# Will this change to a Trainium2 kernel pass its check?

The kernel runs 3 model parts in a row (gte, moonl, ernie) on the 8 cores of one Trainium2 chip. It is written with Tile and Bass and kept as a source tree under src/, which a build step joins into one file. The check builds it, runs it in the instruction-level simulator with the race detector on, and compares the outputs with a reference. The source before the change passes.

## The change

~~~diff
--- a/src/common/consts.py
+++ b/src/common/consts.py
@@ -1,11 +1,11 @@
 import numpy as np
 from src.common.arena import CONST, CONST_END, stack
 from src.common.isa import BF, F32, P
-from src.common.stream import load
 BIG = -float(2**100)
 ROWS = {"gte_g_a": (0, 6), "gte_b_a": (6, 6), "gte_g_m": (12, 6), "gte_b_m": (18, 6), "moonl_g_a": (24, 8), "moonl_g_m": (32, 8),
         "moonl_g_c": (40, 2), "ernie_g_a": (42, 8), "ernie_g_m": (50, 8)}
 NROWS = 58
+PARAMS = 13
 PLAN = stack(
     CONST, CONST_END,
     ("id_f", (P, P), F32), ("id", (P, P), BF), ("ones", (P, P), BF), ("mask_f", (P, P), F32), ("mask", (P, P), BF), ("swap_f", (P, P), F32),
@@ -32,11 +32,14 @@
         pair = "o (%s d) -> o x h d"
         nc.scalar.dma_start(row[:, 0:128].rearrange(pair % "x h", h=2, x=2), bias[:, 0:128].rearrange(pair % "h x", h=2, x=2)).then_inc(s.par_in, 16)
         nc.scalar.dma_start(row[:, 128:192], bias[:, 128:192]).then_inc(s.par_in, 16)
-def sp_loads(k):
-    c, ins = k.c, k.ins
-    out = [load(f"par{j % 3}", c.par_rows[row : row + n, :], ins[name][:].rearrange("(t p) -> t p", p=P)) for j, (name, (row, n)) in enumerate(ROWS.items())]
-    out += [load("ecs", c.ecs_rows[:, 64 * j : 64 * j + 64], ins[f"ernie_{n}"][:, :]) for j, n in enumerate(("cos", "sin"))]
-    return out + [load(n, getattr(c, n)[:], k.tables[n][:, :]) for n in ("mask_f", "swap_f")]
+def pool_loads(k):
+    c, ins, s = k.c, k.ins, k.s
+    moves = [(c.par_rows[row : row + n, :], ins[name][:].rearrange("(t p) -> t p", p=P)) for name, (row, n) in ROWS.items()]
+    moves += [(c.ecs_rows[:, 64 * j : 64 * j + 64], ins[f"ernie_{n}"][:, :]) for j, n in enumerate(("cos", "sin"))]
+    moves += [(getattr(c, n)[:], k.tables[n][:, :]) for n in ("mask_f", "swap_f")]
+    for dst, src in moves:
+        k.nc.gpsimd.dma_start(dst, src).then_inc(s.prm, 16)
+    assert len(moves) == PARAMS
 def pool(k):
     nc, c, s = k.nc, k.c, k.s
     nc.gpsimd.memset(c.zero[:], 0.0)
--- a/src/common/params.py
+++ b/src/common/params.py
@@ -1,9 +1,7 @@
-from src.common.consts import NROWS
-from src.common.stream import landed
+from src.common.consts import NROWS, PARAMS
 def pe(k):
     pe, c, s = k.nc.tensor, k.c, k.s
-    for j in range(3):
-        landed(k, pe, f"par{j}")
+    pe.wait_ge(s.prm, 16 * PARAMS)
     pe.wait_ge(s.dg, 8)
     pe.transpose(k.bank.bf(2, NROWS), c.par_rows[:], c.id[:NROWS, :NROWS]).then_inc(s.pcp, 1)
     pe.wait_ge(s.pcd, 1)
@@ -12,9 +10,8 @@
     last.then_inc(s.pcp, 1)
 def dve(k):
     dve, c, s = k.nc.vector, k.c, k.s
-    landed(k, dve, "ecs")
+    dve.wait_ge(s.prm, 16 * PARAMS)
     dve.tensor_copy(c.ecs_rep[:], c.ecs_rows[:].rearrange("p (j e) -> p j e", j=2).unsqueeze(3).to_broadcast([1, 2, 64, 2])).then_inc(s.pcd, 1)
-    landed(k, dve, "mask_f")
     dve.tensor_copy(c.mask[:], c.mask_f[:]).then_inc(s.pcd, 1)
     dve.wait_ge(s.pcp, 1)
     dve.tensor_copy(c.par[:], k.bank.bf(2, NROWS)).then_inc(s.pcd, 1)
--- a/src/common/sems.py
+++ b/src/common/sems.py
@@ -1,7 +1,7 @@
 from types import SimpleNamespace
 RING = 12
 NAMES = (
-    "boot", "par_in", "par", "cs4", "wh", "xp", "xt_d", "xt_a", "csp", "tab", "own", "ones", "pcp", "pcd",
+    "boot", "prm", "par_in", "par", "cs4", "wh", "xp", "xt_d", "xt_a", "csp", "tab", "own", "ones", "pcp", "pcd",
     "qk", "raw", "rp", "vp", "vv",
     "sm", "rd", "dg", "st", "p", "pv", "ls", "nm",
     "nz", "ns", "nc", "nq", "ng", "nl", "nr", "nt", "no",
--- a/src/gte/attn.py
+++ b/src/gte/attn.py
@@ -42,7 +42,6 @@
                            weights=lambda h, i: g.pT[:, h % 2, i, :], scale=SCALE, mx=g.mx, diag=g.diag, sums=sums, normal=normal)
 def pe(k, a):
     k.nc.tensor.wait_ge(k.s.rp, 30)
-    k.nc.tensor.wait_ge(k.s.own, 2)
     k.nc.tensor.wait_ge(k.s.vv, 3)
     k.nc.tensor.wait_ge(k.s.ones, 2)
     attention.pe(k, a)
--- a/src/gte/loads.py
+++ b/src/gte/loads.py
@@ -11,10 +11,11 @@
         out.append(load(f"w{n}", getattr(g, f"w{n}")[:], ins[f"gte_w_{n}"][:, :].rearrange("(p t) n -> p t n", p=128)))
     return out + [load("bv", g.bv[:], ins["gte_b_v"][:].partition_broadcast(128))]
 def own(k):
-    g, ins = k.g, k.ins
-    x = ins["gte_x"][:, :].rearrange("(j r) d -> r j d", r=8)[bass.ds(k.pid, 1)]
-    out = [load("xo", g.xo[0:64, :], x[:, 16:80, :].squeeze(0)), load("xo", g.xo[64:80, :], x[:, 0:16, :].squeeze(0))]
-    wo = ins["gte_w_o"][:, :].rearrange("(g x) d -> x g d", x=192)
+    g, x = k.g, k.ins["gte_x"][:, :].rearrange("(j r) d -> r j d", r=8)[bass.ds(k.pid, 1)]
+    return [load("xo", g.xo[0:64, :], x[:, 16:80, :].squeeze(0)), load("xo", g.xo[64:80, :], x[:, 0:16, :].squeeze(0))]
+def out_w(k):
+    g, wo = k.g, k.ins["gte_w_o"][:, :].rearrange("(g x) d -> x g d", x=192)
+    out = []
     for j in range(0, 4, 2):
         out += [load("gwo", g.woA[:, j : j + 2], wo[0:128, j : j + 2]), load("gwo", g.woB[64:128, j : j + 2], wo[128:192, j : j + 2])]
     return out
--- a/src/gte/turn.py
+++ b/src/gte/turn.py
@@ -39,9 +39,9 @@
 def pe_own(k):
     pe, g, s = k.nc.tensor, k.g, k.s
     landed(k, pe, "xo")
-    pe.wait_ge(s.vv, 3)
+    pe.wait_ge(s.dg, 8)
     for t in range(6):
-        last = pe.transpose(k.bank.bf(3, 480)[:, 80 * t : 80 * t + 80], g.xo[:, t * 128 : t * 128 + 128], k.c.id[:80, :80])
+        last = pe.transpose(k.bank.bf(1, 480)[:, 80 * t : 80 * t + 80], g.xo[:, t * 128 : t * 128 + 128], k.c.id[:80, :80])
     last.then_inc(s.own, 1)
 def evacuate(k, engine_copy, engine, n, sem):
     engine.wait_ge(k.s.xp, n + 1)
@@ -72,7 +72,7 @@
     table(k, nc.scalar.copy, nc.scalar, 1, k.g.sinT)
 def act_own(k):
     k.nc.scalar.wait_ge(k.s.own, 1)
-    k.nc.scalar.copy(k.g.xoT[:].rearrange("p t n -> p (t n)"), k.bank.bf(3, 480)).then_inc(k.s.own, 1)
+    k.nc.scalar.copy(k.g.xoT[:].rearrange("p t n -> p (t n)"), k.bank.bf(1, 480)).then_inc(k.s.own, 1)
 def pool(k):
     nc, g, s = k.nc, k.g, k.s
     rows = lambda j: g.cs4[:, :, j].rearrange("p t (h d) -> p t h d", h=4)
--- a/src/schedule.py
+++ b/src/schedule.py
@@ -31,7 +31,7 @@
     land = [(k.g.land0, 12, 80), (k.m.land1, 16, 64)]
     clear = [stream.load("land", dst[:].rearrange("p r n -> p (r n)").rearrange("p (x n) -> p x n", n=512),
                          k.c.zero[:rows].unsqueeze(1).to_broadcast([rows, n, 512])) for dst, n, rows in land]
-    items = g_loads.gate_w(k) + m_loads.queries(k) + [gate(s.ones, 1)] + clear
+    items = g_loads.own(k) + m_loads.queries(k) + [gate(s.ones, 1)] + clear
     items += [gate(s.nm, 3)] + g_loads.up_w(k)
     items += [gate(s.no, 1)] + g_loads.down_w(k) + m_loads.latent(k) + m_loads.out_w(k)[:4]
     items += [gate(s.pt, 1), gate(s.up, 4)] + m_loads.out_w(k)[4:] + m_loads.gate_w(k)
@@ -42,13 +42,12 @@
     return items
 def sp(k):
     nc, s = k.nc, k.s
-    first = g_loads.inputs(k)
+    first = g_loads.inputs(k) + g_loads.out_w(k) + g_loads.gate_w(k)
     stream.issue(k, first, window=sems.RING)
     k.pid = nc.sync.partition_id()
-    small, rest = g_loads.own(k) + consts.sp_loads(k), loads(k)
-    k.at = stream.places(first + small + rest)
-    stream.issue(k, small, len(first), window=sems.RING)
-    stream.issue(k, rest, len(first + small))
+    rest = loads(k)
+    k.at = stream.places(first + rest)
+    stream.issue(k, rest, len(first))
     for arrived, n, done in ((s.l0, 2, s.done0), (s.l1, 4, s.done1)):
         nc.sync.wait_ge(s.rw, n)
         nc.sync.wait_ge(arrived, FIRST_GOT)
@@ -56,6 +55,7 @@
 def pool(k):
     nc, s = k.nc, k.s
     consts.pool(k)
+    consts.pool_loads(k)
     g_turn.pool(k)
     g_qkv.pool(k)
     g_attn.pool(k)
@@ -80,8 +80,8 @@
     k.pid_pe = k.nc.tensor.partition_id()
     g_turn.pe(k)
     g_qkv.pe(k)
+    g_attn.pe(k, k.ga)
     g_turn.pe_own(k)
-    g_attn.pe(k, k.ga)
     params.pe(k)
     g_oproj.pe(k)
     g_mlp.pe(k)
@@ -103,8 +103,8 @@
     k.nc.scalar.preload_act_table_set("natural_log_exp_and_others")
     g_turn.act(k)
     g_qkv.act(k)
+    attention.act(k, k.ga)
     g_turn.act_own(k)
-    attention.act(k, k.ga)
     g_oproj.act(k)
     g_mlp.act(k)
     m_inp.act(k)
~~~

## Review

The change moves parameter loads from the sync ring to the pool queue, moves the xo transpose to bank 1 after attention, and drops a wait. This read is to find the order of the sync engine and of pool in src/schedule.py.

~~~text
$ cat -n src/schedule.py | sed -n '1,80p'
1	from types import SimpleNamespace
2	from src.common import arena, attention, consts, params, sems, stream
3	from src.common.exchange import FIRST_GOT, SENT
4	from src.ernie import attn as e_attn
5	from src.ernie import keys as e_keys
6	from src.ernie import loads as e_loads
7	from src.ernie import mlp as e_mlp
8	from src.ernie import oproj as e_oproj
9	from src.ernie import plan as e_plan
10	from src.ernie import qkv as e_qkv
11	from src.gte import attn as g_attn
12	from src.gte import loads as g_loads
13	from src.gte import mlp as g_mlp
14	from src.gte import oproj as g_oproj
15	from src.gte import plan as g_plan
16	from src.gte import qkv as g_qkv
17	from src.gte import rows as g_rows
18	from src.gte import turn as g_turn
19	from src.moonl import attn as m_attn
20	from src.moonl import inp as m_inp
21	from src.moonl import lift as m_lift
22	from src.moonl import loads as m_loads
23	from src.moonl import mlp as m_mlp
24	from src.moonl import oproj as m_oproj
25	from src.moonl import plan as m_plan
26	from src.moonl import proj as m_proj
27	from src.moonl import reorder as m_reorder
28	from src.moonl import rows as m_rows
29	def loads(k):
30	    s, gate = k.s, stream.gate
31	    land = [(k.g.land0, 12, 80), (k.m.land1, 16, 64)]
32	    clear = [stream.load("land", dst[:].rearrange("p r n -> p (r n)").rearrange("p (x n) -> p x n", n=512),
33	                         k.c.zero[:rows].unsqueeze(1).to_broadcast([rows, n, 512])) for dst, n, rows in land]
34	    items = g_loads.gate_w(k) + m_loads.queries(k) + [gate(s.ones, 1)] + clear
35	    items += [gate(s.nm, 3)] + g_loads.up_w(k)
36	    items += [gate(s.no, 1)] + g_loads.down_w(k) + m_loads.latent(k) + m_loads.out_w(k)[:4]
37	    items += [gate(s.pt, 1), gate(s.up, 4)] + m_loads.out_w(k)[4:] + m_loads.gate_w(k)
38	    items += [gate(s.rq, 6), gate(s.qx, 1)] + m_loads.up_w(k)[:5]
39	    items += [gate(s.nm, 5)] + m_loads.up_w(k)[5:]
40	    items += [gate(s.no, 5)] + m_loads.down_w(k) + e_loads.keys(k)
41	    items += [gate(s.pt, 2)] + e_loads.proj(k) + e_loads.values(k) + e_loads.out_w(k) + e_loads.mlp_w(k)
42	    return items
43	def sp(k):
44	    nc, s = k.nc, k.s
45	    first = g_loads.inputs(k)
46	    stream.issue(k, first, window=sems.RING)
47	    k.pid = nc.sync.partition_id()
48	    small, rest = g_loads.own(k) + consts.sp_loads(k), loads(k)
49	    k.at = stream.places(first + small + rest)
50	    stream.issue(k, small, len(first), window=sems.RING)
51	    stream.issue(k, rest, len(first + small))
52	    for arrived, n, done in ((s.l0, 2, s.done0), (s.l1, 4, s.done1)):
53	        nc.sync.wait_ge(s.rw, n)
54	        nc.sync.wait_ge(arrived, FIRST_GOT)
55	        nc.sync.nop().then_inc(done, 1)
56	def pool(k):
57	    nc, s = k.nc, k.s
58	    consts.pool(k)
59	    g_turn.pool(k)
60	    g_qkv.pool(k)
61	    g_attn.pool(k)
62	    g_oproj.pool(k)
63	    m_inp.pool(k)
64	    for t in range(8):
65	        m_reorder.pool(k, t)
66	    g_mlp.pool(k)
67	    stream.landed(k, nc.gpsimd, "land")
68	    m_proj.pool(k)
69	    m_lift.pool(k)
70	    g_rows.pool(k)
71	    e_mlp.clear(k)
72	    m_attn.pool(k)
73	    m_oproj.pool(k)
74	    m_mlp.pool(k)
75	    e_oproj.pool(k)
76	    m_rows.pool(k)
77	    e_mlp.pool(k)
78	    nc.gpsimd.wait_ge(s.sent, 18 * SENT)
79	def pe(k):
80	    k.pid_pe = k.nc.tensor.partition_id()
~~~

The sync engine issues inputs, then own and the small parameters, then the gated list; pool starts with consts.pool. This read is to find what stream.issue, landed, places and window do with slots and waits.

~~~text
$ cat -n src/common/stream.py | sed -n '1,80p'
1	from src.common.sems import RING
2	WINDOW = 4
3	def load(name, dst, src):
4	    return (name, dst, src)
5	def gate(sem, count):
6	    return (None, sem, count)
7	def places(items):
8	    at = {}
9	    for i, (name, _, _) in enumerate(x for x in items if x[0]):
10	        at.setdefault(name, []).append(i)
11	    return at
12	def issue(k, items, i=0, window=WINDOW):
13	    sp, ring = k.nc.sync, k.s.ring
14	    for name, a, b in items:
15	        if name is None:
16	            sp.wait_ge(a, b)
17	            continue
18	        for j in (i - RING, i - window):
19	            if j >= 0 and (j == i - window or window < RING):
20	                sp.wait_ge(ring[j % RING], 16 * (j // RING + 1))
21	        sp.dma_start(a, b).then_inc(ring[i % RING], 16)
22	        i += 1
23	def landed(k, engine, name):
24	    for i in k.at[name][-RING:]:
25	        engine.wait_ge(k.s.ring[i % RING], 16 * (i // RING + 1))
26	def rows(name, dst, src, tiles, step):
27	    view = src[:, :].rearrange("(t p) n -> p t n", p=128)
28	    return [load(name, dst[:, t : min(t + step, tiles)], view[:, t : min(t + step, tiles)]) for t in range(0, tiles, step)]
~~~

The order of pe and act after line 80 was not shown. This read is to find which work stands before and after pe_own, act_own and params on each engine.

~~~text
$ cat -n src/schedule.py | sed -n '79,158p'
79	def pe(k):
80	    k.pid_pe = k.nc.tensor.partition_id()
81	    g_turn.pe(k)
82	    g_qkv.pe(k)
83	    g_turn.pe_own(k)
84	    g_attn.pe(k, k.ga)
85	    params.pe(k)
86	    g_oproj.pe(k)
87	    g_mlp.pe(k)
88	    m_inp.pe(k)
89	    m_proj.pe(k)
90	    g_rows.pe(k)
91	    m_lift.pe(k)
92	    m_attn.pe(k, k.ma)
93	    m_oproj.pe(k)
94	    m_mlp.pe(k, lambda g: [e_keys.pe(k, n) for n in range(3 * g, 3 * g + 3)])
95	    e_qkv.pe(k)
96	    e_attn.pe(k)
97	    m_rows.pe(k)
98	    e_oproj.pe(k)
99	    e_mlp.pe(k)
100	    e_mlp.finish_pe(k)
101	def act(k):
102	    consts.act_loads(k)
103	    k.nc.scalar.preload_act_table_set("natural_log_exp_and_others")
104	    g_turn.act(k)
105	    g_qkv.act(k)
106	    g_turn.act_own(k)
107	    attention.act(k, k.ga)
108	    g_oproj.act(k)
109	    g_mlp.act(k)
110	    m_inp.act(k)
111	    m_proj.act(k)
112	    m_lift.act(k)
113	    attention.act(k, k.ma)
114	    m_oproj.act(k)
115	    m_mlp.act(k, lambda g: [e_keys.take(k, n) for n in range(3 * g, 3 * g + 3) if n % 2])
116	    e_qkv.act(k)
117	    e_attn.act(k)
118	    e_oproj.act(k)
119	    e_mlp.act(k)
120	def dve(k):
121	    k.pid_dve = k.nc.vector.partition_id()
122	    g_turn.dve(k)
123	    g_qkv.dve(k)
124	    attention.dve(k, k.ga)
125	    params.dve(k)
126	    g_oproj.dve(k)
127	    g_mlp.dve(k, lambda g: [m_reorder.dve(k, t) for t in (2 * g, 2 * g + 1)])
128	    m_inp.dve(k)
129	    m_proj.dve(k)
130	    g_rows.dve(k)
131	    m_lift.dve(k)
132	    attention.dve(k, k.ma)
133	    m_oproj.dve(k)
134	    m_mlp.dve(k, lambda g: [e_keys.take(k, n) for n in range(3 * g, 3 * g + 3) if n % 2 == 0])
135	    e_qkv.dve(k)
136	    e_attn.dve(k)
137	    m_rows.dve(k)
138	    e_oproj.dve(k)
139	    e_mlp.dve(k)
140	    e_mlp.finish_dve(k)
141	def run(tc, ins, outs):
142	    nc = tc.nc
143	    k = SimpleNamespace(tc=tc, nc=nc, ins=ins, outs=outs, s=sems.make(tc), bank=arena.Banks(nc), tables=consts.tables(nc))
144	    k.c, k.g, k.m, k.e = (arena.place(nc, p) for p in (consts.PLAN, g_plan.PLAN, m_plan.PLAN, e_plan.PLAN))
145	    k.ga, k.ma = g_attn.describe(k), m_attn.describe(k)
146	    with tc.tile_critical(name="layers"):
147	        for program in (sp, pool, pe, act, dve):
148	            program(k)
149	    out = outs[0][:, :].rearrange("(j r) d -> j r d", r=8)
150	    nc.sync.dma_start(out[16:80], k.g.land0[0:64])
151	    nc.sync.dma_start(out[0:16], k.g.land0[64:80])
152	    nc.sync.dma_start(outs[1][:, :].rearrange("(i r) d -> i r d", r=8), k.m.land1[:])
153	    nc.sync.dma_start(outs[2][:, :], k.e.erows[:])
~~~

The change moves the consumer of xo and the bank of its transpose. This read is to find the banks and semaphores that src/gte/turn.py uses up to line 80.

~~~text
$ cat -n src/gte/turn.py | sed -n '1,80p'
1	from src.common.isa import ALU, spread
2	from src.common.stream import landed
3	from src.gte.loads import ORDER
4	def pieces(tile):
5	    t = (128 * tile - 128) % 640
6	    out, row = [], 0
7	    while row < 128:
8	        n = min(128 - row, 320 - (t + row) % 320)
9	        out.append((row, n, (t + row) // 320, (t + row) % 320 // 8))
10	        row += n
11	    return out
12	def place(engine_copy, dst, src, tile):
13	    for row, n, half, j in pieces(tile):
14	        out = dst[:, :, 320 * half : 320 * half + 320].rearrange("p t (r j) -> p t r j", r=8)[..., j : j + n // 8]
15	        last = engine_copy(out, src[:, :, row : row + n].rearrange("p t (j r) -> p t r j", r=8))
16	    return last
17	def x_bank(k, n):
18	    return k.bank.bf(n % 2, 768).rearrange("p (t n) -> p t n", t=6)
19	def table_bank(k, j):
20	    return k.bank.bf(2 + j, 640)
21	def pe(k):
22	    pe, g, s = k.nc.tensor, k.g, k.s
23	    pe.wait_ge(s.boot, 17)
24	    for n, tile in enumerate(ORDER):
25	        landed(k, pe, f"x{tile}")
26	        if n >= 2:
27	            pe.wait_ge(s.xt_a if n % 2 else s.xt_d, n // 2)
28	        for t in range(6):
29	            last = pe.transpose(x_bank(k, n)[:, t, :], g.x[:, tile, t::6], k.c.id[:])
30	        last.then_inc(s.xp, 1)
31	    pe.wait_ge(s.par_in, 64)
32	    pe.transpose(k.bank.bf(4, 2), k.c.b_rows[:, 0:128], k.c.id[:2, :2])
33	    pe.transpose(k.bank.bf(4, 2, rows=(0, 64), at=2), k.c.b_rows[:, 128:192], k.c.id[:2, :2]).then_inc(s.csp, 1)
34	    pe.wait_ge(s.cs4, 3)
35	    for j in range(2):
36	        for tile in range(5):
37	            last = pe.transpose(table_bank(k, j)[:, 128 * tile : 128 * tile + 128], g.cs4[:, tile, j, :], k.c.id[:])
38	        last.then_inc(s.csp, 1)
39	def pe_own(k):
40	    pe, g, s = k.nc.tensor, k.g, k.s
41	    landed(k, pe, "xo")
42	    pe.wait_ge(s.vv, 3)
43	    for t in range(6):
44	        last = pe.transpose(k.bank.bf(3, 480)[:, 80 * t : 80 * t + 80], g.xo[:, t * 128 : t * 128 + 128], k.c.id[:80, :80])
45	    last.then_inc(s.own, 1)
46	def evacuate(k, engine_copy, engine, n, sem):
47	    engine.wait_ge(k.s.xp, n + 1)
48	    place(engine_copy, k.g.xT[:], x_bank(k, n), ORDER[n]).then_inc(sem, 1)
49	def table(k, engine_copy, engine, j, dst):
50	    engine.wait_ge(k.s.csp, j + 2)
51	    for tile in range(5):
52	        last = place(engine_copy, dst[:].unsqueeze(1), table_bank(k, j)[:, 128 * tile : 128 * tile + 128].unsqueeze(1), tile)
53	    last.then_inc(k.s.tab, 1)
54	def dve(k):
55	    nc, c, s = k.nc, k.c, k.s
56	    nc.vector.wait_ge(s.boot, 16)
57	    nc.vector.tensor_copy(c.id[:], c.id_f[:]).then_inc(s.boot, 1)
58	    for j in range(2):
59	        for q in range(4):
60	            nc.vector.memset(c.pick[32 * q : 32 * q + 32, j : j + 1], float(q % 2 == j))
61	    for n in (0, 2):
62	        evacuate(k, nc.vector.tensor_copy, nc.vector, n, s.xt_d)
63	    nc.vector.wait_ge(s.csp, 1)
64	    nc.vector.tensor_copy(c.qkb[:, 0:2], k.bank.bf(4, 2))
65	    nc.vector.tensor_copy(c.qkb[0:64, 2:4], k.bank.bf(4, 2, rows=(0, 64), at=2)).then_inc(s.par, 1)
66	    evacuate(k, nc.vector.tensor_copy, nc.vector, 4, s.xt_d)
67	    table(k, nc.vector.tensor_copy, nc.vector, 0, k.g.cosT)
68	def act(k):
69	    nc, s = k.nc, k.s
70	    for n in (1, 3):
71	        evacuate(k, nc.scalar.copy, nc.scalar, n, s.xt_a)
72	    table(k, nc.scalar.copy, nc.scalar, 1, k.g.sinT)
73	def act_own(k):
74	    k.nc.scalar.wait_ge(k.s.own, 1)
75	    k.nc.scalar.copy(k.g.xoT[:].rearrange("p t n -> p (t n)"), k.bank.bf(3, 480)).then_inc(k.s.own, 1)
76	def pool(k):
77	    nc, g, s = k.nc, k.g, k.s
78	    rows = lambda j: g.cs4[:, :, j].rearrange("p t (h d) -> p t h d", h=4)
79	    landed(k, nc.gpsimd, "cos")
80	    nc.gpsimd.tensor_copy(rows(0), spread(g.cs[:, 0], 2, 4)).then_inc(s.cs4, 1)
~~~

The change drops the wait on own from g_attn.pe. This read is to find what the rest of src/gte/attn.py sets and waits for.

~~~text
$ cat -n src/gte/attn.py | sed -n '1,80p'
1	from types import SimpleNamespace
2	from src.common import attention, exchange
3	from src.gte.config import SCALE, TILES
4	DIAG = (((0, 0, 0, 128), (128, 1, 0, 128), (256, 2, 0, 64)), ((0, 2, 64, 64), (64, 3, 0, 128), (192, 4, 0, 128)), ((0, 5, 0, 128), (128, 6, 0, 128), (256, 7, 0, 64)))
5	def describe(k):
6	    nc, g = k.nc, k.g
7	    def queries(h):
8	        return g.qB[:] if h == 2 else g.qm[:, 320 * h : 320 * h + 320]
9	    def keys(h):
10	        return g.kB if h == 2 else g.kA
11	    def bank_m(n):
12	        return k.bank.f32(2 * (n % 2), 640, rows=(0, 64 if n == 7 else 128))
13	    def bank_t(h, i):
14	        return k.bank.f32(4 + (5 * h + i) % 2, 320)
15	    def scores(n):
16	        q = g.qm[:, 128 * n : 128 * n + 128] if n < 5 else g.qB[:, 128 * (n - 5) : min(320, 128 * (n - 4))]
17	        for cols in (slice(0, 512), slice(512, 640)):
18	            last = nc.tensor.matmul(bank_m(n)[:, cols], q, keys(n // 5 * 2)[:, cols], start=True, stop=True)
19	        return last
20	    def scores_t(h, i):
21	        st = bank_t(h, i)
22	        nc.tensor.matmul(st, keys(h)[:, 128 * i : 128 * i + 128], queries(h), start=True, stop=False)
23	        for j, (first, n, row, rows) in enumerate(DIAG[h]):
24	            on = slice(row, row + rows)
25	            last = nc.tensor.matmul(st[:, first : first + rows], k.c.ones[on, :], g.diag[on, n, on], start=False, stop=j == 2)
26	        return last
27	    def bank_v(h):
28	        return k.bank.f32(6 + h % 2, 320)
29	    def values(h, i):
30	        at = max(0, 128 * h - 64)
31	        return nc.tensor.matmul(bank_v(h), g.v[:, i, at : at + 128], g.pT[:, h % 2, i, :], start=i == 0, stop=i == 4)
32	    def sums(h):
33	        mix, ones = (slice(64, 128), slice(0, 64)) if h else (slice(0, 64), slice(64, 128))
34	        return bank_v(h)[ones, :], g.rc[mix, h % 2, :]
35	    def normal(h):
36	        mix = slice(64, 128) if h else slice(0, 64)
37	        out, mixed, recip = (g.mixB if h == 2 else g.mixA)[mix, :], bank_v(h)[mix, :], g.rc[mix, h % 2, :]
38	        if h != 1:
39	            return [(out, mixed, recip)]
40	        return [(out[:, 256:320], mixed[:, 0:64], recip[:, 0:64]), (out[:, 0:256], mixed[:, 64:320], recip[:, 64:320])]
41	    return SimpleNamespace(tiles=TILES, t=5, slots=2, m0=0, t0=0, h0=0, scores=scores, scores_t=scores_t, values=values, bank_m=bank_m, bank_t=bank_t,
42	                           weights=lambda h, i: g.pT[:, h % 2, i, :], scale=SCALE, mx=g.mx, diag=g.diag, sums=sums, normal=normal)
43	def pe(k, a):
44	    k.nc.tensor.wait_ge(k.s.rp, 30)
45	    k.nc.tensor.wait_ge(k.s.own, 2)
46	    k.nc.tensor.wait_ge(k.s.vv, 3)
47	    k.nc.tensor.wait_ge(k.s.ones, 2)
48	    attention.pe(k, a)
49	def pool(k):
50	    g, s = k.g, k.s
51	    pattern = "R p (S n) -> S p (R n)"
52	    k.nc.gpsimd.wait_ge(s.nm, 2)
53	    exchange.to_all(k, g.recvA[:], g.mixA[:], s.xa, "rearrange", pattern, n=40)
54	    k.nc.gpsimd.wait_ge(s.nm, 3)
55	    exchange.to_all(k, g.recvB[64:128, :], g.mixB[64:128, :], s.xb, "rearrange", pattern, n=40)
~~~

The new pe_own waits for dg at 8, after attention. This read is to find who increments dg and which banks attention uses on each engine.

~~~text
$ cat -n src/common/attention.py | sed -n '1,80p'
1	from src.common.isa import ACT, ALU, AX
2	def pe(k, a):
3	    pe, s = k.nc.tensor, k.s
4	    def score(n):
5	        if n >= a.slots:
6	            pe.wait_ge(s.dg, a.m0 + n - a.slots + 1)
7	        a.scores(n).then_inc(s.sm, 1)
8	    def mix(h, i):
9	        if i == 0 and h >= 2:
10	            pe.wait_ge(s.nm, a.h0 + h - 1)
11	        pe.wait_ge(s.p, a.t0 + a.t * h + i + 1)
12	        last = a.values(h, i)
13	        if i == a.t - 1:
14	            last.then_inc(s.pv, 1)
15	    for n in a.tiles[0]:
16	        score(n)
17	    for h, tiles in enumerate(a.tiles):
18	        ahead = a.tiles[h + 1] if h + 1 < len(a.tiles) else ()
19	        for i in range(a.t):
20	            n = a.t * h + i
21	            if n >= 2:
22	                pe.wait_ge(s.p, a.t0 + n - 1)
23	            if i == 0:
24	                pe.wait_ge(s.dg, a.m0 + tiles[-1] + 1)
25	            a.scores_t(h, i).then_inc(s.st, 1)
26	            if i < len(ahead):
27	                score(ahead[i])
28	            if i:
29	                mix(h, i - 1)
30	        mix(h, a.t - 1)
31	def act(k, a):
32	    act, s = k.nc.scalar, k.s
33	    def normal(h):
34	        sums, recip = a.sums(h)
35	        act.wait_ge(s.pv, a.h0 + h + 1)
36	        act.activation(recip, sums, ACT.Ln).then_inc(s.ls, 1)
37	        act.wait_ge(s.ls, 2 * (a.h0 + h) + 1)
38	        act.activation(recip, recip, ACT.Exp, scale=-1.0).then_inc(s.ls, 1)
39	    for h in range(len(a.tiles)):
40	        for i in range(a.t):
41	            act.wait_ge(s.st, a.t0 + a.t * h + i + 1)
42	            act.activation(a.weights(h, i), a.bank_t(h, i), ACT.Exp, scale=a.scale).then_inc(s.p, 1)
43	            if h and i == 1:
44	                normal(h - 1)
45	    normal(len(a.tiles) - 1)
46	def dve(k, a):
47	    dve, s = k.nc.vector, k.s
48	    def maxima(n):
49	        ps = a.bank_m(n)
50	        rows = ps.shape[0]
51	        dve.wait_ge(s.sm, a.m0 + n + 1)
52	        dve.tensor_reduce(a.mx[:rows, n : n + 1], ps, axis=AX.X, op=ALU.max).then_inc(s.rd, 1)
53	        dve.wait_ge(s.rd, a.m0 + n + 1)
54	        dve.tensor_scalar(a.diag[:rows, n, :rows], k.c.id[:rows, :rows], a.mx[:rows, n : n + 1], -1.0, op0=ALU.mult, op1=ALU.mult).then_inc(s.dg, 1)
55	    def normal(h):
56	        dve.wait_ge(s.ls, 2 * (a.h0 + h) + 2)
57	        for out, mixed, recip in a.normal(h):
58	            last = dve.tensor_tensor(out, mixed, recip, op=ALU.mult)
59	        last.then_inc(s.nm, 1)
60	    for h, tiles in enumerate(a.tiles):
61	        for n in tiles:
62	            maxima(n)
63	        if h >= 2:
64	            normal(h - 2)
65	    for h in range(max(0, len(a.tiles) - 2), len(a.tiles)):
66	        normal(h)
~~~

Attention uses banks 0 to 7; the lines so far do not show what g_oproj waits for. This read is to find its banks, its waits and its read of xoT.

~~~text
$ cat -n src/gte/oproj.py | sed -n '1,80p'
1	from src.common import exchange, norms
2	from src.common.consts import col
3	from src.common.exchange import GOT
4	from src.common.stream import landed
5	def out(k):
6	    return k.bank.f32(0, 480).rearrange("p (t n) -> p t n", t=6)
7	def sums(k, bank):
8	    return k.bank.f32(bank, 80), k.bank.f32(bank, 80, at=80)
9	def pe(k):
10	    pe, g, s = k.nc.tensor, k.g, k.s
11	    landed(k, pe, "gwo")
12	    pe.wait_ge(s.xa, GOT)
13	    for m in range(6):
14	        for j in range(4):
15	            pe.matmul(out(k)[:, m, :], g.woA[:, j, m * 128 : m * 128 + 128], g.recvA[:, j * 80 : j * 80 + 80], start=m == 0 and j == 0, stop=False)
16	    pe.wait_ge(s.xb, GOT)
17	    for m in range(6):
18	        for j in range(4):
19	            last = pe.matmul(out(k)[:, m, :], g.woB[64:128, j, m * 128 : m * 128 + 128], g.recvB[64:128, j * 80 : j * 80 + 80], start=False, stop=m == 5 and j == 3)
20	    last.then_inc(s.op, 1)
21	    norms.ln_pe(k, 0, 0, g.zb[:], g.sq[:], sums(k, 1))
22	def act(k):
23	    g = k.g
24	    norms.ln_act(k, 0, 0, g.c[:], g.sq[:], g.rs[:], sums(k, 1), k.c.eps[:, 0:1])
25	def dve(k):
26	    dve, g, s = k.nc.vector, k.g, k.s
27	    dve.wait_ge(s.own, 2)
28	    dve.wait_ge(s.op, 1)
29	    norms.ln_dve_sum(k, 0, out(k), g.xoT[:], g.zb[:], g.z[:])
30	    norms.ln_dve(k, 0, 0, g.z[:], g.c[:], g.xg[:], g.rs[:], sums(k, 1), col(k, "gte_b_a"), (g.x1T[:, 0], g.x1[:]))
31	def pool(k):
32	    g, s = k.g, k.s
33	    norms.ln_pool(k, 0, 0, g.c[:], g.xg[:], col(k, "gte_g_a"))
34	    k.nc.gpsimd.wait_ge(s.no, 1)
35	    exchange.to_partner(k, g.x1T[:, 1], g.x1T[:, 0], s.xx1)
~~~

The dropped own wait also ordered the earlier act work before attention on pe. This read is to find which banks g_qkv uses on each engine and what covers them.

~~~text
$ cat -n src/gte/qkv.py | sed -n '1,80p'
1	from concourse import bass
2	from src.common.isa import ACT, ALU
3	from src.common.stream import landed
4	BANKS = ((4, 5), (6, 7), (0, 1))
5	VBANKS = ((2, (0, 1)), (3, (2, 3)), (4, (4,)))
6	def block_bank(k, b, part):
7	    return k.bank.f32(BANKS[b][part], 320, rows=(0, 64 if part else 128))
8	def v_bank(k, i):
9	    bank, tiles = VBANKS[i]
10	    return k.bank.f32(bank, 192 * len(tiles)).rearrange("p (t n) -> p t n", n=192)
11	def pe(k):
12	    pe, g, s = k.nc.tensor, k.g, k.s
13	    mine = k.pid_pe % 2
14	    for b in range(3):
15	        if b == 0:
16	            pe.wait_ge(s.xt_d, 2)
17	            pe.wait_ge(s.xt_a, 1)
18	            pe.wait_ge(s.wh, 2)
19	            pe.wait_ge(s.par, 1)
20	        elif b == 1:
21	            pe.wait_ge(s.xt_a, 2)
22	            pe.wait_ge(s.xt_d, 3)
23	        else:
24	            pe.wait_ge(s.wh, 4)
25	        cols = bass.ds(mine * 320, 320) if b == 2 else slice(320 * b, 320 * b + 320)
26	        for part, w in enumerate((g.wqh, g.wq) if b == 2 else (g.wkh, g.wk)):
27	            for t in range(6):
28	                last = pe.matmul(block_bank(k, b, part), w[:, t, 128:192] if part else w[:, t, :], g.xT[:, t, cols], start=t == 0, stop=t == 5)
29	            last.then_inc(s.qk, 1)
30	    landed(k, pe, "wv")
31	    pe.wait_ge(s.tab, 2)
32	    for i, (_, tiles) in enumerate(VBANKS):
33	        if i == 2:
34	            pe.wait_ge(s.raw, 1)
35	        for j, tile in enumerate(tiles):
36	            for t in range(6):
37	                last = pe.matmul(v_bank(k, i)[:, j], g.xT[:, t, tile * 128 : tile * 128 + 128], g.wv[:, t, :], start=t == 0, stop=t == 5)
38	        last.then_inc(s.vp, 1)
39	def act(k):
40	    act, g, s = k.nc.scalar, k.g, k.s
41	    act.wait_ge(s.par, 1)
42	    for b in range(3):
43	        j = 0 if b == 2 else 1
44	        for part, (raw, bias) in enumerate(((g.rawA, k.c.qkb[:, j : j + 1]), (g.rawB, k.c.qkb[0:64, 2 + j : 3 + j]))):
45	            act.wait_ge(s.qk, 2 * b + part + 1)
46	            act.activation(raw[:, 320 * b : 320 * b + 320], block_bank(k, b, part), ACT.Identity, bias=bias).then_inc(s.raw, 1)
47	def rotate(k, b, out_a, out_b, cols):
48	    dve, g, s = k.nc.vector, k.g, k.s
49	    a, bb = g.rawA[:, 320 * b : 320 * b + 320], g.rawB[:, 320 * b : 320 * b + 320]
50	    t = [g.t[:, j] for j in range(4)]
51	    mul = lambda out, x, y: dve.tensor_tensor(out, x, y, op=ALU.mult).then_inc(s.rp, 1)
52	    if b:
53	        dve.wait_ge(s.rp, 9 * b)
54	    dve.wait_ge(s.raw, 2 * b + 1)
55	    mul(t[0], a, g.cosT[:, cols])
56	    mul(t[1][0:64], a[64:128], g.sinT[64:128, cols])
57	    mul(t[1][64:128], a[0:64], g.sinT[0:64, cols])
58	    dve.wait_ge(s.raw, 2 * b + 2)
59	    mul(t[2][0:64], bb, g.cosT[0:64, cols])
60	    dve.wait_ge(s.rp, 9 * b + 3)
61	    dve.tensor_tensor(out_a, t[0], t[1], op=ALU.add).then_inc(s.rp, 1)
62	    mul(t[3][0:32], bb[32:64], g.sinT[32:64, cols])
63	    mul(t[3][32:64], bb[0:32], g.sinT[0:32, cols])
64	    dve.wait_ge(s.rp, 9 * b + 7)
65	    dve.tensor_tensor(out_b[0:32], t[2][0:32], t[3][0:32], op=ALU.subtract).then_inc(s.rp, 1)
66	    dve.tensor_tensor(out_b[32:64], t[2][32:64], t[3][32:64], op=ALU.add).then_inc(s.rp, 1)
67	def dve(k):
68	    dve, g, s = k.nc.vector, k.g, k.s
69	    dve.wait_ge(s.tab, 2)
70	    for b in range(2):
71	        cols = slice(320 * b, 320 * b + 320)
72	        rotate(k, b, g.kA[:, cols], g.kB[:, cols], cols)
73	    rotate(k, 2, g.qA[:], g.qB[:], bass.ds(k.pid_dve % 2 * 320, 320))
74	    dve.wait_ge(s.rp, 27)
75	    for j, (out, cols) in enumerate(((slice(0, 320), slice(0, 320)), (slice(320, 384), slice(256, 320)), (slice(384, 640), slice(0, 256)))):
76	        dve.tensor_scalar(g.qm[:, out], g.qA[:, cols], k.c.pick[:, min(j, 1) : min(j, 1) + 1], None, op0=ALU.mult).then_inc(s.rp, 1)
77	    landed(k, dve, "bv")
78	    for i, (_, tiles) in enumerate(VBANKS):
79	        dve.wait_ge(s.vp, i + 1)
80	        heads = lambda ap: ap.rearrange("p t (h d) -> p t h d", h=3)
~~~

The lines so far give the region name CONST without its offset. This read is to find the offset of CONST and the layout of the banks.

~~~text
$ cat -n src/common/arena.py | sed -n '1,70p'
1	from types import SimpleNamespace
2	from src.common.isa import BF, F32, P
3	KB = 1024
4	CONST, CONST_END = 16 * KB, 21 * KB
5	LAND, LAND_END = 21 * KB, 58 * KB
6	ACTS, ACTS_END = 58 * KB, 97 * KB
7	W0, W1, W2, W3, END = 97 * KB, 142 * KB, 154 * KB, 186 * KB, 223 * KB + 512
8	BANK = 512
9	def place(nc, plan):
10	    return SimpleNamespace(**{n: nc.alloc_sbuf_tensor_at(n, list(shape), dtype, offset=off) for n, (off, shape, dtype) in plan.items()})
11	def stack(start, end, *items):
12	    plan, at = {}, start
13	    for name, shape, dtype in items:
14	        size = 4 if dtype == F32 else 2
15	        for n in shape[1:]:
16	            size *= n
17	        plan[name] = (at, shape, dtype)
18	        at += (size + 31) // 32 * 32
19	    assert at <= end, (items[0][0], at, end)
20	    return plan
21	class Banks:
22	    def __init__(self, nc):
23	        self.all = nc.alloc_psum_tensor("banks", [P, 8 * BANK], F32)
24	    def f32(self, bank, cols, rows=(0, P), at=0):
25	        return self.all[rows[0]:rows[1], bank * BANK + at : bank * BANK + at + cols]
26	    def bf(self, bank, cols, rows=(0, P), at=0):
27	        return self.all[rows[0]:rows[1], bank * BANK + at // 2 : bank * BANK + (at + cols) // 2].bitcast(BF)
~~~

The pe matmuls of the norm write bank 1, where act_own now reads. This read is to find what norms waits for before that write.

~~~text
$ cat -n src/common/norms.py | sed -n '1,80p'
1	from src.common.isa import ACT, ALU, cast, spread
2	TABLES = "natural_log_exp_and_others"
3	def colsum(nc, out, ones, src, tiles):
4	    for j, t in enumerate(tiles):
5	        last = nc.tensor.matmul(out, ones, src[:, t, :], start=j == 0, stop=j == len(tiles) - 1)
6	    return last
7	def act_rstd(k, total, count, eps, n, rs):
8	    act, s = k.nc.scalar, k.s
9	    act.activation(rs, total, ACT.Ln, bias=eps, scale=1.0 / count).then_inc(s.nl, 1)
10	    act.wait_ge(s.nl, n + 1)
11	    act.activation(rs, rs, ACT.Exp, scale=-0.5).then_inc(s.nr, 1)
12	def ln_pe(k, ln, rms, zb, sq, psum):
13	    nc, s = k.nc, k.s
14	    tiles = list(range(zb.shape[1]))
15	    nc.tensor.wait_ge(s.nz, 2 * ln + 1)
16	    colsum(nc, psum[0], k.c.ones[:], zb, tiles).then_inc(s.ns, 1)
17	    nc.tensor.wait_ge(s.nq, ln + rms + 1)
18	    colsum(nc, psum[1], k.c.ones[:], sq, tiles).then_inc(s.ns, 1)
19	def ln_act(k, ln, rms, c, sq, rs, psum, eps):
20	    act, s = k.nc.scalar, k.s
21	    act.wait_ge(s.nc, ln + 1)
22	    act.activation(sq, c, ACT.Square).then_inc(s.nq, 1)
23	    act.wait_ge(s.ns, 2 * ln + rms + 2)
24	    act_rstd(k, psum[1], 128 * c.shape[1], eps, ln + rms, rs)
25	def ln_pool(k, ln, rms, c, xg, gain):
26	    pool, s = k.nc.gpsimd, k.s
27	    pool.wait_ge(s.nc, ln + 1)
28	    pool.tensor_tensor(xg, c, cast(gain, c.shape[2]), op=ALU.mult).then_inc(s.ng, 1)
29	def ln_dve_sum(k, ln, a, b, zb, z):
30	    dve, s = k.nc.vector, k.s
31	    dve.tensor_tensor(zb, a, b, op=ALU.add).then_inc(s.nz, 1)
32	    dve.tensor_tensor(z, a, b, op=ALU.add).then_inc(s.nz, 1)
33	def ln_dve(k, ln, rms, z, c, xg, rs, psum, bias, outs):
34	    dve, s = k.nc.vector, k.s
35	    n, toks = z.shape[1:]
36	    dve.wait_ge(s.ns, 2 * ln + rms + 1)
37	    dve.wait_ge(s.nz, 2 * ln + 2)
38	    dve.scalar_tensor_tensor(c, spread(psum[0], 1, n), -1.0 / (128 * n), z, op0=ALU.mult, op1=ALU.add).then_inc(s.nc, 1)
39	    dve.wait_ge(s.ng, ln + rms + 1)
40	    dve.wait_ge(s.nr, ln + rms + 1)
41	    dve.tensor_tensor(c, xg, spread(rs, 1, n), op=ALU.mult).then_inc(s.nt, 1)
42	    dve.wait_ge(s.nt, ln + 1)
43	    for out in outs:
44	        dve.tensor_tensor(out, c, cast(bias, toks), op=ALU.add).then_inc(s.no, 1)
45	def rms_act(k, ln, rms, x, sq, rs, psum, tiles, eps):
46	    act, s = k.nc.scalar, k.s
47	    act.activation(sq, x, ACT.Square).then_inc(s.nq, 1)
48	    act.wait_ge(s.ns, 2 * ln + rms + 1)
49	    act_rstd(k, psum, 128 * tiles, eps, ln + rms, rs)
50	def rms_pe(k, ln, rms, sq, psum, tiles):
51	    nc, s = k.nc, k.s
52	    nc.tensor.wait_ge(s.nq, ln + rms + 1)
53	    colsum(nc, psum, k.c.ones[:], sq, tiles).then_inc(s.ns, 1)
54	def rms_dve(k, ln, rms, xg, rs, out):
55	    dve, s = k.nc.vector, k.s
56	    dve.wait_ge(s.ng, ln + rms + 1)
57	    dve.wait_ge(s.nr, ln + rms + 1)
58	    dve.tensor_tensor(out, xg, spread(rs, 1, xg.shape[1]), op=ALU.mult).then_inc(s.no, 1)
~~~

The end of src/gte/qkv.py was cut off. This read is to find who increments vv, wh and ones.

~~~text
$ cat -n src/gte/qkv.py | sed -n '76,110p'
76	        dve.tensor_scalar(g.qm[:, out], g.qA[:, cols], k.c.pick[:, min(j, 1) : min(j, 1) + 1], None, op0=ALU.mult).then_inc(s.rp, 1)
77	    landed(k, dve, "bv")
78	    for i, (_, tiles) in enumerate(VBANKS):
79	        dve.wait_ge(s.vp, i + 1)
80	        heads = lambda ap: ap.rearrange("p t (h d) -> p t h d", h=3)
81	        out = g.v[:, tiles[0] : tiles[-1] + 1, :]
82	        out = out.rearrange("p t (h d) -> p t h d", d=64)[:, :, 0::2]
83	        bias = g.bv[:].rearrange("p (h d) -> p h d", h=3).unsqueeze(1).to_broadcast([128, len(tiles), 3, 64])
84	        dve.tensor_tensor(out, heads(v_bank(k, i)), bias, op=ALU.add).then_inc(s.vv, 1)
85	def pool(k):
86	    pool, g, s = k.nc.gpsimd, k.g, k.s
87	    for dst, src, name in ((g.wkh, g.wk, "wk"), (g.wqh, g.wq, "wq")):
88	        landed(k, pool, name)
89	        for x in range(2):
90	            half = src[:, :, 0:128].rearrange("p t (h x d) -> p t x h d", h=2, x=2)[:, :, x]
91	            pool.tensor_copy(dst[:].rearrange("p t (x h d) -> p t x h d", x=2, h=2)[:, :, x], half).then_inc(s.wh, 1)
92	    pool.memset(g.v[:].rearrange("p t (h d) -> p t h d", d=64)[:, :, 1::2], 1.0).then_inc(s.ones, 1)
~~~

Pool now carries thirteen plain transfers before its exchanges. This grep is to find the scratch size in lib/concourse/bass.py.

~~~text
$ grep -rnE 'scratch_size|scratch|def alloc_semaphore|[Rr]an out of sem|semaphore.*(exhaust|limit|max)' lib/concourse/bass.py
(library or docs, not printed)
~~~

Bank 1 is used by block 2, attention's score tiles, the norm sums and the x transposes, among others, so the new transpose is judged against those. The question left is whether the check agrees that the moved waits still order each access.

## Verdict

1. The change moves the xo transpose after attention into bank 1, drops attention's own wait, reorders sync loads, and puts thirteen parameter loads on gpsimd.
2. Bank 1: attention.py increments dg after each maximum has been read; dg at 8 covers the eight score tiles. The norm sums write bank 1 after nz, which oproj.py lines 27 to 29 increments after own at 2. Bank 1 is closed.
3. Dropped wait: banks 0, 1, 5, 6 and 7 are read by act before raw 6, covered by rp at 30; banks 2, 3 and 4 by vv at 3. The dropped wait is closed; xoT is read behind oproj.py line 27.
4. pe_own follows attention.pe and act_own follows attention.act, and attention waits for neither. No cycle appears; pool_loads waits for nothing.
5. stream.py lines 18 to 23: each ring slot is reused after its earlier load landed, and k.at uses the new positions, so the renumbering holds. own is built after k.pid.
6. prm receives 13 transfers of 16 and both waits ask 208, so no partial count passes. swap_f and mask_f are covered by it. The docstring of lib/concourse/bass.py puts the scratch for DGE descriptors at SBUF address 0, by default 16384 bytes of each partition; CONST starts at 16 KB, so it lies above a scratch of that default size.
7. The heaviest risk is the dropped own wait; it comes out ordered. Semaphore supply was not read and is open, likely ample.

Forecast: passes.

## The check

~~~text
tile_stack_gte_moonl_ernie.py: 42 modules, 1621 lines
Relative error of output 0 in the simulator: 3.659e-03
Relative error of output 1 in the simulator: 6.453e-03
Relative error of output 2 in the simulator: 8.099e-03
1 passed
~~~

## What the pass rests on

The check passed with three small relative errors. The question now is whether the wait on own at 2 in src/gte/oproj.py line 27 is what orders act_own's copy with its reader.

With attention's wait on own removed, the wait on own at 2 in src/gte/oproj.py line 27 is left to order the scalar engine's copy into xoT with the vector engine's sum that reads xoT, and, through nz, with the norm sums that write bank 1. The wait on op comes from pe, which does not wait for the copy. Without line 27 the race detector should report the xoT read against the copy, although the copy likely finishes earlier in time.

~~~diff
--- a/src/gte/oproj.py
+++ b/src/gte/oproj.py
@@ -24,7 +24,6 @@
     norms.ln_act(k, 0, 0, g.c[:], g.sq[:], g.rs[:], sums(k, 1), k.c.eps[:, 0:1])
 def dve(k):
     dve, g, s = k.nc.vector, k.g, k.s
-    dve.wait_ge(s.own, 2)
     dve.wait_ge(s.op, 1)
     norms.ln_dve_sum(k, 0, out(k), g.xoT[:], g.zb[:], g.z[:])
     norms.ln_dve(k, 0, 0, g.z[:], g.c[:], g.xg[:], g.rs[:], sums(k, 1), col(k, "gte_b_a"), (g.x1T[:, 0], g.x1[:]))
~~~

The run should give a data race: RaceCondition from the race detector, on xoT between the Activation copy and the vector read, or on PSUM bank 1 between that copy's read and a pe matmul.

~~~text
tile_stack_gte_moonl_ernie.py: 42 modules, 1620 lines
E   concourse.bass_interp.WorkerRaceCondition: Worker process crashed during simulation: 1 (exit code 1), 2 (exit code 1), 4 (exit code 1), 5 (exit code 1), 6 (exit code 1), 7 (exit code 1), 8 (exit code 1)
E   Worker 1 raised bass_rust.RaceCondition: Single-core race (core 0)
E   READ(timed_kernel/xoT_114) without proper synchronization with prior op WRITE(timed_kernel/xoT_114) which is Activation instruction #41, but this READ is only synchronized with Activation instructions through #40.
E   Prior Instruction I-5975 : ACT TensorCopy wait:S[own]>=1 out=[dt.bfloat16@timed_kernel/xoT_114_set:[[480, 128], [1, 480]]] in=[dt.bfloat16@banks_set+1024:[[8192, 128], [1, 480]]]  update:S[own]++1 layer=timed_kernel
E   Current Instruction I-6225 : DVE TensorTensor wait:S[op]>=1 out=[dt.bfloat16@timed_kernel/zb_149_set:[[480, 128], [1, 480]]] in=[dt.float32@banks_set:[[4096, 128], [1, 480]], dt.bfloat16@timed_kernel/xoT_114_set:[[480, 128], [1, 480]]] op=AluOpType.add  update:S[nz]++1 layer=timed_kernel
E   Prior WRITE AP: PhysicalAccessPattern(ap=[[480, 128], [1, 480]], offset=0, dtype=dt.bfloat16, dynamic_ap_info=None, memref='timed_kernel/xoT_114', memsetref='timed_kernel/xoT_114_set', shape_register=None, bass_ap=None)
E   Current READ AP: PhysicalAccessPattern(ap=[[480, 128], [1, 480]], offset=0, dtype=dt.bfloat16, dynamic_ap_info=None, memref='timed_kernel/xoT_114', memsetref='timed_kernel/xoT_114_set', shape_register=None, bass_ap=None)
E   Shadow view of prior WRITE:465
E   Shadow view of current READ:465
E   Prior Instruction Traceback:
E     File "test_sim_stack_gte_moonl_ernie.py", line 1161, in test_tile_stack_gte_moonl_ernie
E       _rtest()
E     File "test_sim_stack_gte_moonl_ernie.py", line 867, in test_tile_stack_gte_moonl_ernie
E       _ret = tile_stack_gte_moonl_ernie_kernel(tc, ins, outs)
E     File "src/main.py:6, in tile_stack_gte_moonl_ernie_kernel
E       schedule__run(tc, ins, outs)
E     File "src/schedule.py:148, in schedule__run
E       program(k)
E     File "src/schedule.py:107, in schedule__act
E       gte_turn__act_own(k)
E     File "src/gte/turn.py:75, in gte_turn__act_own
E       k.nc.scalar.copy(k.g.xoT[:].rearrange("p t n -> p (t n)"), k.bank.bf(1, 480)).then_inc(k.s.own, 1)
E   Current Instruction Traceback:
E     File "test_sim_stack_gte_moonl_ernie.py", line 1161, in test_tile_stack_gte_moonl_ernie
E       _rtest()
E     File "test_sim_stack_gte_moonl_ernie.py", line 867, in test_tile_stack_gte_moonl_ernie
E       _ret = tile_stack_gte_moonl_ernie_kernel(tc, ins, outs)
E     File "src/main.py:6, in tile_stack_gte_moonl_ernie_kernel
E       schedule__run(tc, ins, outs)
E     File "src/schedule.py:148, in schedule__run
E       program(k)
E     File "src/schedule.py:126, in schedule__dve
E       gte_oproj__dve(k)
E     File "src/gte/oproj.py:28, in gte_oproj__dve
E       common_norms__ln_dve_sum(k, 0, gte_oproj__out(k), g.xoT[:], g.zb[:], g.z[:])
E     File "src/common/norms.py:31, in common_norms__ln_dve_sum
E       dve.tensor_tensor(zb, a, b, op=common_isa__ALU.add).then_inc(s.nz, 1)
E   caused by RuntimeError: in instruction I-6225: OpDebugInfo(OpDebugInfoData { op_name: None, tensorizer_id: None, filename: Some("tile_stack_gte_moonl_ernie.py"), lineno: Some(402), bass_funcname: Some("common_norms__ln_dve_sum"), kernel_name: Some("test_tile_stack_gte_moonl_ernie:timed_kernel"), 
E   (The other workers' errors are in this exception's `raised`, and on stderr.)
1 failed
~~~

## Why

In the changed kernel, act_own (src/gte/turn.py) copies bank 1 into xoT after attention and raises own to 2, while attention on pe no longer waits for it. The wait on own at 2 in src/gte/oproj.py line 27 orders that copy before the vector engine's sum reads xoT. The changed kernel passed; with that line removed, worker 1 raised RaceCondition on xoT, between the Activation copy and the DVE read, which waited on op. The runs do not isolate the dg wait before the bank 1 transposes, the prm count of 208 or the reordered ring loads. In both versions that passed, the vector engine waited for own at 2 before reading xoT; in the run that failed, that wait was gone and the wait on op did not order the copy before the read.

Read before the verdict: src/schedule.py:1-80, src/common/stream.py:1-80, src/schedule.py:79-158, src/gte/turn.py:1-80, src/gte/attn.py:1-80, src/common/attention.py:1-80, src/gte/oproj.py:1-80, src/gte/qkv.py:1-80, src/common/arena.py:1-70, src/common/norms.py:1-80, src/gte/qkv.py:76-110.
